# Will this change to a Trainium2 kernel pass its check?

The kernel runs 3 model parts in a row (aimv2, helium, llama1b) on the 8 cores of one Trainium2 chip. It is written with Tile and Bass and kept as a source tree under src/, which a build step joins into one file. The check builds it, runs it in the instruction-level simulator with the race detector on, and compares the outputs with a reference. The source before the change passes.

## The change

~~~diff
--- a/src/helium/loads.py
+++ b/src/helium/loads.py
@@ -11,9 +11,13 @@
 def load_angles(k, b):
     loads = [(raw, raw[:], k.ins[name][:, :].rearrange("(t p) c -> p t c", p=P)) for raw, name in ((b.cosn, "helium_cos"), (b.sinn, "helium_sin"))]
     k.stream.load("load_angles", loads)
+def load_queries(k, b, after):
+    k.stream.load("load_helium_q", rows(k, b, 0)[:1], after=after)
 def load_front(k, b, after):
     low, high = rows(k, b, 0), rows(k, b, 1)
-    k.stream.load("load_helium", [low[1], low[0], low[2], high[1], high[0], high[2]], after=after)
+    k.stream.load("load_helium", [low[1], high[0], low[2]], after=after)
+def load_upper(k, b, after):
+    k.stream.load("load_helium_up", rows(k, b, 1)[1:], after=after)
 def load_back(k, b, after):
     src = k.ins["helium_w_o"][:, :].rearrange("(k p) c -> p k c", p=P)
     k.stream.load("load_helium_o", pieces(b.wo, b.wo[:], src, 8), after=after)
--- a/src/llama1b/loads.py
+++ b/src/llama1b/loads.py
@@ -1,5 +1,5 @@
 from src.common.stream import pieces
-from src.common.types import CORES, P
+from src.common.types import P
 from src.llama1b.config import SEQS
 def load_cache(k, c, which, halves, after):
     src = k.ins[{"k": "llama1b_k_past", "v": "llama1b_v_past"}[which]][:, 0, :, :].rearrange("b (p t) e -> p b t e", p=P)
@@ -8,15 +8,11 @@
     k.stream.load("load_cache", [both[i] for i in halves], after=after)
 def pairs(ap):
     return ap.rearrange("(r p j) c -> p r (j c)", p=P, j=2)
-def queries(k, c, half):
-    r = slice(half * CORES // 2, (half + 1) * CORES // 2)
-    return c.wq, c.wq[:].rearrange("p (r j) c -> p r (j c)", j=2)[:, r, :], pairs(k.ins["llama1b_w_q"][:, :])[:, r, :]
 def load_queries(k, c, after):
-    k.stream.load("load_llama1b", [queries(k, c, 0)], after=after)
+    k.stream.load("load_llama1b", [(c.wq, c.wq[:].rearrange("p (r j) c -> p r (j c)", j=2), pairs(k.ins["llama1b_w_q"][:, :]))], after=after)
 def load_front(k, c, after):
     ins = k.ins
-    loads = [queries(k, c, 1)]
-    loads += [(c.wkv, c.wkv[:, :, i, :, :].rearrange("p r j c -> p r (j c)"), pairs(ins[f"llama1b_w_{name}"][:, :])) for i, name in enumerate("kv")]
+    loads = [(c.wkv, c.wkv[:, :, i, :, :].rearrange("p r j c -> p r (j c)"), pairs(ins[f"llama1b_w_{name}"][:, :])) for i, name in enumerate("kv")]
     for raw, name in ((c.cosn, "cos"), (c.sinn, "sin")):
         loads.append((raw, raw[:], ins[f"llama1b_{name}"][0:1, :].to_broadcast([P, 32])))
     k.stream.load("load_llama1b", loads, after=after)
--- a/src/schedule.py
+++ b/src/schedule.py
@@ -69,19 +69,19 @@
         (scores, a, 1), (a_qkv.products_v, a, (6, 7)), (scores, a, 2), (scores, a, 3), (exponents, a, 1), (values, a),
         (queries, a, 0, 1), (scores, a, 0), (exponents, a, 2),
         (warm, 4, 2), (divide, a, 1), (weights, a, 1), (exponents, a, 3), (warm, 5, 2), (copy, a, 1, dve), (mix, a, 1), (send_mix, a, 1),
+        (h_loads.load_queries, b, [a.mixs[1]]),
         (divide, a, 2), (weights, a, 2), (warm, 6, 1), (copy, a, 2, act), (exponents, a, 0), (mix, a, 2), (send_mix, a, 2),
-        (divide, a, 3), (weights, a, 3), (warm, 5, 2), (copy, a, 3, dve), (mix, a, 3), (send_mix, a, 3),
+        (divide, a, 3), (weights, a, 3), (warm, 5, 2), (copy, a, 3, dve), (mix, a, 3),
         (gains.turn, 4, 2), (divide, a, 0), gain(dve, a.wg, range(1)), (warm, 4, 1),
-        (project, a, 1), (send_x1, a, 1), (weights, a, 0), (copy, a, 0, act), gain(dve, a.wg, range(1, 5)), (warm, 4, 2), (mix, a, 0),
-        (project, a, 2), (send_x1, a, 2), gain(dve, a.wg, range(5, 8)), gain(act, a.wu, range(2)),
-        (project, a, 3), (send_x1, a, 3), (send_mix, a, 0), (h_loads.load_front, b, [a.x1s[3]]), gain(act, a.wu, range(2, 4)), (warm, 4, 6),
+        (project, a, 1), (send_x1, a, 1), (send_mix, a, 3), (weights, a, 0), (copy, a, 0, act), gain(dve, a.wg, range(1, 5)), (warm, 4, 2), (mix, a, 0),
+        (project, a, 2), (send_x1, a, 2), (h_loads.load_front, b, [a.x1s[2]]), gain(dve, a.wg, range(5, 8)), gain(act, a.wu, range(4)), (warm, 4, 6),
         (sq, a, 1, dve), gain(dve, a.wu, range(4, 8)),
         (up, a, 1, 0, range(4)), (sums, a, 1), (roots, a, 1), (up, a, 1, 0, range(4, 8)), (halve, a, 1), (activate, a, 1), (up, a, 1, 1), (multiply, a, 1),
-        (turn, a, 1), (down, a, 1, dve, act), (send_down, a, 1),
+        (turn, a, 1), (down, a, 1, dve, act), (send_down, a, 1), (h_loads.load_upper, b, [a.dns[1]]), (project, a, 3), (send_x1, a, 3), (send_mix, a, 0),
         (sq, a, 2, dve), (up, a, 2, 0), (h_weights.twice, b), (sums, a, 2), (roots, a, 2), scale(dve, 0, range(3)), (halve, a, 2), (activate, a, 2),
         (up, a, 2, 1), (sq, a, 3, act), scale(dve, 0, (3, 4)), (multiply, a, 2), (h_weights.angles, b, (4, 5)), (warm, 2, 3), (turn, a, 2),
         scale(act, 1, range(4)), (project, a, 0), scale(dve, 0, (5, 6, 7)), (warm, 2, 1),
-        (a_fold.run, a, 1), (a_fold.send, a, 1), scale(dve, 1, (5, 6, 7)), (down, a, 2, act, act),
+        (a_fold.run, a, 1), (a_fold.send, a, 1), (h_loads.load_back, b, [a.ys[1]]), (l_loads.load_queries, c, [a.ys[1]]), scale(dve, 1, (5, 6, 7)), (down, a, 2, act, act),
         (send_down, a, 2), scale(act, 1, (4,)), (h_weights.add_up, b, range(4)), (up, a, 3, 0), (sums, a, 3), (roots, a, 3),
         (h_weights.add_up, b, (5, 6, 7, 4)), (halve, a, 3), (activate, a, 3), (up, a, 3, 1), (send_x1, a, 0), (multiply, a, 3), (warm, 7, 1),
     ]
@@ -93,7 +93,7 @@
     swap, values, table, rotate, own = h_qkv.swap, h_qkv.values, h_norm.table, h_qkv.rotate, h_project.own_columns
     mix = lambda t, h: [(h_att.mix, b, t, h), (h_att.send, b, t, h)]
     return [
-        (sq, a, b, 0, act), (h_loads.load_back, b, [a.zR[0]]), (l_loads.load_queries, c, [a.zR[0]]),
+        (sq, a, b, 0, act),
         (products, a, b, 0, 0), (rounded, b, 0, 0), (sums, b, 0), (roots, b, 0), (products, a, b, 0, 1), (swap, b, 0, 0),
         (products, a, b, 0, 2), (rounded, b, 0, 1), (rotate, b, 0, 0), (swap, b, 0, 1), (values, b, 0), (spread, b, 0), (table, b, 0), (rotate, b, 0, 1), (own, a, b, 0),
         (warm, 4, 3),
@@ -101,20 +101,21 @@
         (divide, b, 0, 0), (divide, b, 0, 1), (weights, b, 0, 0, dve), (weights, b, 0, 1, act), (warm, 5, 1), *mix(0, 0), *mix(0, 1), (send_z, a, 2), (turn, a, 3),
         (down, a, 3, dve, act), (a_up.squares, a, 0, act), (up, a, 0, 0), (a_up.sums, a, 0), (a_up.roots, a, 0), (a_up.halve, a, 0), (a_up.activate, a, 0),
         (up, a, 0, 1), (send_down, a, 3), (a_up.multiply, a, 0), (a_fold.all_rows, a, 1, act, 3),
-        (h_project.run, b, 0), (l_loads.load_front, c, [b.mixb[0]]),
-        (sq, a, b, 1, dve), (l_enter.pick, b, c), (l_enter.send, c), (products, a, b, 1, 0), (rounded, b, 1, 0), (sums, b, 1), (roots, b, 1),
+        (h_project.run, b, 0),
+        (sq, a, b, 1, dve), (l_enter.pick, b, c), (l_enter.send, c), (l_loads.load_front, c, [c.xs]), (l_loads.load_cache, c, "k", [0, 1], [c.xs]), (products, a, b, 1, 0), (rounded, b, 1, 0), (sums, b, 1), (roots, b, 1),
         (products, a, b, 1, 1), (swap, b, 1, 0), (products, a, b, 1, 2), (rounded, b, 1, 1), (rotate, b, 1, 0), (swap, b, 1, 1), (values, b, 1),
         (spread, b, 1), (table, b, 1), (rotate, b, 1, 1), (own, a, b, 1), (fold, a, 3), (send_z, a, 3),
         (scores, b, 1, 0), (scores, b, 1, 1), (turn, a, 0), (l_qkv.tables, c),
-        (l_enter.gain, c), (l_loads.load_cache, c, "k", [0, 1], [c.xR]), (l_loads.load_cache, c, "v", [0, 1], [c.xR]), (l_loads.load_back, c, [c.xR]), (exponents, b, 1, 0), (exponents, b, 1, 1),
+        (l_enter.gain, c), (l_loads.load_cache, c, "v", [0, 1], [c.xR]), (l_loads.load_back, c, [c.xR]), (exponents, b, 1, 0), (exponents, b, 1, 1),
         (l_qkv.products, c, 0), (l_enter.sums, c), (l_enter.roots, c), (l_qkv.scale_tables, c), (divide, b, 1, 0), (divide, b, 1, 1),
         (l_qkv.products, c, 1), (l_qkv.rotate, c), (weights, b, 1, 0, act), (weights, b, 1, 1, act), keys[0], keys[1], keys[2], *mix(1, 0), *mix(1, 1),
-        (l_scores.spread, c), keys[3], (sq, a, b, 2, dve), (products, a, b, 2, 0), (rounded, b, 2, 0), (products, a, b, 2, 1), (sums, b, 2), (roots, b, 2),
-        (swap, b, 2, 0), (products, a, b, 2, 2), (rounded, b, 2, 1), (rotate, b, 2, 0), (values, b, 2), (spread, b, 2), (swap, b, 2, 1), (table, b, 2),
+        (l_scores.spread, c), keys[3], (l_scores.scores, c), (l_scores.exponents, c),
+        (sq, a, b, 2, dve), (products, a, b, 2, 0), (rounded, b, 2, 0), (products, a, b, 2, 1), (sums, b, 2), (roots, b, 2), (l_scores.divide, c),
+        (swap, b, 2, 0), (products, a, b, 2, 2), (l_mix.turn, c), (rounded, b, 2, 1), (rotate, b, 2, 0), (values, b, 2), (spread, b, 2), (swap, b, 2, 1), (table, b, 2),
         (rotate, b, 2, 1), (own, a, b, 2),
-        (h_project.send, b, 0), (outputs.store_y0, a, 1), (outputs.store_y1, b, 0), (l_scores.scores, c), (scores, b, 2, 0), (scores, b, 2, 1), (l_scores.exponents, c), (exponents, b, 2, 0), (l_scores.divide, c),
-        (down, a, 0, act, act), (a_fold.turn_rows, a, 2, 1), (send_down, a, 0), (exponents, b, 2, 1), (l_mix.turn, c), (warm, 0, 1), (divide, b, 2, 0),
-        (l_mix.values, c), (weights, b, 2, 0, act), (divide, b, 2, 1), (a_fold.copy_rows, a, 2, dve, 1), (l_mix.lift, c), (l_mix.send, c), *mix(2, 0), (weights, b, 2, 1, dve),
+        (h_project.send, b, 0), (outputs.store_y0, a, 1), (outputs.store_y1, b, 0), (l_mix.values, c), (scores, b, 2, 0), (scores, b, 2, 1), (l_mix.lift, c), (l_mix.send, c), (exponents, b, 2, 0),
+        (down, a, 0, act, act), (a_fold.turn_rows, a, 2, 1), (send_down, a, 0), (exponents, b, 2, 1), (divide, b, 2, 0),
+        (weights, b, 2, 0, act), (divide, b, 2, 1), (a_fold.copy_rows, a, 2, dve, 1), *mix(2, 0), (weights, b, 2, 1, dve),
         (warm, 2, 1), *mix(2, 1), (warm, 2, 1),
         (h_project.run, b, 1), (h_project.send, b, 1), (outputs.store_y0, a, 2),
         (l_project.run, b, c), (outputs.send_y2, c), (fold, a, 0), (h_project.run_first, b, 2), (a_fold.rows, a, 0), (a_fold.send_rows, a, 0),
~~~

## Review

The change moves loads, sends and projections in src/schedule.py, splits the helium weight load and joins the two halves of the llama1b wq load. What is the order in src/schedule.py before the change up to (send_down, a, 1), and which tiles are named as after?

~~~text
$ cat -n src/schedule.py | sed -n '1,80p'
1	from contextlib import ExitStack
2	from src import outputs
3	from src.aimv2 import attention as a_att
4	from src.aimv2 import fold as a_fold
5	from src.aimv2 import loads as a_loads
6	from src.aimv2 import mlp_down as a_down
7	from src.aimv2 import mlp_up as a_up
8	from src.aimv2 import norm as a_norm
9	from src.aimv2 import plan as a_plan
10	from src.aimv2 import project as a_project
11	from src.aimv2 import qkv as a_qkv
12	from src.common import arena, consts, exchange, gains
13	from src.common.core import Core
14	from src.common.play import CUT, play
15	from src.common.warm import warm
16	from src.helium import attention as h_att
17	from src.helium import loads as h_loads
18	from src.helium import norm as h_norm
19	from src.helium import plan as h_plan
20	from src.helium import project as h_project
21	from src.helium import qkv as h_qkv
22	from src.helium import weights as h_weights
23	from src.llama1b import cache as l_cache
24	from src.llama1b import enter as l_enter
25	from src.llama1b import loads as l_loads
26	from src.llama1b import mix as l_mix
27	from src.llama1b import plan as l_plan
28	from src.llama1b import project as l_project
29	from src.llama1b import qkv as l_qkv
30	from src.llama1b import scores as l_scores
31	def run(tc, ins, outs):
32	    with ExitStack() as stack:
33	        k = Core(tc, ins, outs, stack)
34	        a = a_plan.Plan(k.arena)
35	        b = h_plan.Plan(k.arena, a.receive_end)
36	        c = l_plan.Plan(k.arena, b.work_end, b.receive_end)
37	        k.gains = gains.Gains(k.arena, k.consts.end, arena.CONSTS_END)
38	        with exchange.opened(tc, a.received + b.received + c.received, 32) as k.exchange, tc.manual_schedule():
39	            play(k, "enter", enter(k, a, b, c))
40	            play(k, "aimv2", aimv2(k, a, b, c))
41	            play(k, "helium", helium(k, a, b, c))
42	def enter(k, a, b, c):
43	    dve = k.dve
44	    turn, copy, squares = a_norm.turn, a_norm.copy, a_norm.squares
45	    return [
46	        (a_loads.load_entry, a),
47	        (consts.first,), (warm, 7, 3), CUT,
48	        (consts.rest,), (h_weights.constants, b), CUT,
49	        (a_loads.load_mlp, a), (h_loads.load_angles, b),
50	        (warm, 7, 4), (turn, a, 0), (copy, a, 0, dve), (squares, a, 0), (warm, 7, 3), CUT,
51	        (gains.turn, 7, 1), (warm, 7, 1), CUT,
52	        (turn, a, 1), (copy, a, 1, dve), (squares, a, 1), (turn, a, 2), (copy, a, 2, dve), (squares, a, 2), (warm, 7, 1),
53	        (turn, a, 3), (copy, a, 3, dve), (squares, a, 3), (warm, 7, 4), (a_norm.roots, a),
54	        (a_loads.load_index,), (a_loads.load_own, a),
55	    ]
56	def aimv2(k, a, b, c):
57	    act, dve = k.act, k.dve
58	    scores, exponents, copy, mix, send_mix = a_att.scores, a_att.exponents, a_att.copy, a_att.mix, a_att.send
59	    divide, weights = a_att.divide, a_att.weights
60	    project, send_x1 = a_project.run, a_project.send
61	    gain = lambda lane, w, tiles: (a_up.gains, a, lane, w, tiles)
62	    scale = lambda lane, half, tiles: (h_weights.scale, b, lane, half, tiles)
63	    sq, up, sums, roots = a_up.squares, a_up.products, a_up.sums, a_up.roots
64	    halve, activate, multiply, turn, down, send_down = a_up.halve, a_up.activate, a_up.multiply, a_up.turn, a_down.run, a_down.send
65	    queries, keys, values = a_qkv.copy_queries, a_qkv.copy_keys, a_qkv.copy_values
66	    return [
67	        (a_qkv.gains_qk, a), (a_qkv.gains_v, a), (a_norm.diagonals, a), (a_qkv.products_qk, a),
68	        (a_qkv.products_v, a, range(6)), (queries, a, 1, 1), (keys, a), (queries, a, 2, 2),
69	        (scores, a, 1), (a_qkv.products_v, a, (6, 7)), (scores, a, 2), (scores, a, 3), (exponents, a, 1), (values, a),
70	        (queries, a, 0, 1), (scores, a, 0), (exponents, a, 2),
71	        (warm, 4, 2), (divide, a, 1), (weights, a, 1), (exponents, a, 3), (warm, 5, 2), (copy, a, 1, dve), (mix, a, 1), (send_mix, a, 1),
72	        (divide, a, 2), (weights, a, 2), (warm, 6, 1), (copy, a, 2, act), (exponents, a, 0), (mix, a, 2), (send_mix, a, 2),
73	        (divide, a, 3), (weights, a, 3), (warm, 5, 2), (copy, a, 3, dve), (mix, a, 3), (send_mix, a, 3),
74	        (gains.turn, 4, 2), (divide, a, 0), gain(dve, a.wg, range(1)), (warm, 4, 1),
75	        (project, a, 1), (send_x1, a, 1), (weights, a, 0), (copy, a, 0, act), gain(dve, a.wg, range(1, 5)), (warm, 4, 2), (mix, a, 0),
76	        (project, a, 2), (send_x1, a, 2), gain(dve, a.wg, range(5, 8)), gain(act, a.wu, range(2)),
77	        (project, a, 3), (send_x1, a, 3), (send_mix, a, 0), (h_loads.load_front, b, [a.x1s[3]]), gain(act, a.wu, range(2, 4)), (warm, 4, 6),
78	        (sq, a, 1, dve), gain(dve, a.wu, range(4, 8)),
79	        (up, a, 1, 0, range(4)), (sums, a, 1), (roots, a, 1), (up, a, 1, 0, range(4, 8)), (halve, a, 1), (activate, a, 1), (up, a, 1, 1), (multiply, a, 1),
80	        (turn, a, 1), (down, a, 1, dve, act), (send_down, a, 1),
~~~

Memory placement decides which overlaps the moved loads can hit. Which regions does src/common/arena.py define?

~~~text
$ cat -n src/common/arena.py | sed -n '1,50p'
1	from types import SimpleNamespace
2	from src.common.types import BF16, F32, P
3	SLAB = 207 * 1024
4	BANKS = 8
5	K = 1024
6	ENTRY, ENTRY_KEYS, ENTRY_END = 0, 16 * K, 24 * K
7	WEIGHTS1, WEIGHTS1_END = 24 * K, 49 * K
8	WORK1, WORK1_END = 49 * K, 88 * K
9	SOFTMAX1 = WORK1
10	HEADS1 = WORK1 + 8 * K
11	HIDDEN1, HIDDEN1_END = WORK1 + 12 * K, WORK1 + 12 * K + 7040
12	DOWN1 = WORK1_END - 11 * K
13	WEIGHTS2, WEIGHTS2_END = 88 * K, 112 * K
14	TWIN2, TWIN2_END = WEIGHTS2 + 8 * K, WEIGHTS2 + 16 * K
15	WORK2, WORK2_END = 112 * K, 132 * K
16	CONSTS, CONSTS_END = 132 * K, 136 * K
17	RECEIVE, RECEIVE_END = 136 * K, 206 * K
18	assert RECEIVE_END <= SLAB
19	AIMV2 = SimpleNamespace(
20	    rows=(0, 1, 2, 3), q=4, k=5, v=6, table=7,
21	    scores=(0, 1, 2, 3), weights=(4, 7), mix=(5, 6), project=(7, 1, 2, 3),
22	    gate=(4, 4, 6, 4), up=(5, 5, 7, 5), hidden=(0, 1), third=(4, 4, 6, 4), down=((6, 7), (2, 3), (2, 3), (2, 3)),
23	    fold=(2, 6, 2, 2), out=(2, 3, 3, 3),
24	)
25	HELIUM = SimpleNamespace(
26	    norm=(1, 0), raw=((6, 7), (6, 7), (4, 5)), swapped=(4, 5, 7), scores=((6, 7), (6, 7), (4, 5)), weights=(0, 1), project=(2, 5), halves=(7, 6),
27	)
28	LLAMA1B = SimpleNamespace(chain=3, qkv=2, past=2, values=2, keys=(6, 4, 5, 2))
29	class Arena:
30	    def __init__(self, nc, stack):
31	        self.nc = nc
32	        self.slab = stack.enter_context(nc.sbuf_tensor("slab", [P, SLAB // 2], BF16))
33	        self.base = nc.sbuf_base - SLAB
34	        self.bank = [stack.enter_context(nc.psum_tensor(f"bank{i}", [P, 512], F32)) for i in range(BANKS)]
35	        self.used = {}
36	    def place(self, name, shape, dtype, at, end=SLAB):
37	        size = 2 if dtype == BF16 else 4
38	        for n in shape[1:]:
39	            size *= n
40	        assert at % 64 == 0 and at + size <= end, (name, at, size, end)
41	        tensor = self.nc.alloc_sbuf_tensor_at(name, list(shape), dtype, offset=self.base + at)
42	        self.used[name] = (at, at + size)
43	        return tensor, -(-(at + size) // 64) * 64
44	    def lay(self, places, at, end, prefix=""):
45	        out = {}
46	        for name, (shape, dtype) in places.items():
47	            out[name], at = self.place(prefix + name, shape, dtype, at, end)
48	        return out, at
49	def wide(bank):
50	    return bank.bitcast(BF16)
~~~

The helium tiles loaded by the moved calls are placed in src/helium/plan.py. Which regions do they fill?

~~~text
$ cat -n src/helium/plan.py | sed -n '1,53p'
1	from src.common import arena
2	from src.common.places import Places, per
3	from src.common.types import BF16, CORES, F32, P
4	from src.helium.config import COLUMNS, HEADS, KT, OUT, OUT_KT, TILES
5	WEIGHTS = {
6	    "wqkv": ([P, KT, COLUMNS], BF16),
7	    "wtwin": ([P, KT, COLUMNS], BF16),
8	    "wo": ([P, OUT_KT, OUT], BF16),
9	}
10	WORK = {
11	    "cosn": ([P, TILES, 64], BF16),
12	    "sinn": ([P, TILES, 64], BF16),
13	    "twice": ([P, 2, TILES, 64, 2], BF16),
14	    "angles": ([P, 2, TILES * P], BF16),
15	    "onesf": ([P, P], F32),
16	    "qkT": ([P, HEADS + 1, TILES * P], BF16),
17	    "v": ([P, TILES, P], BF16),
18	    **per(TILES, "zown", [P, 2, P], BF16),
19	    **per(TILES, "diag", [P, P], F32),
20	    **per(2, "qkb", [P, 3 * P], BF16),
21	    **per(TILES, "mixsa", [P, P], BF16),
22	    **per(TILES, "mixsb", [P, P], BF16),
23	    **per(TILES - 1, "ys", [P, OUT], BF16),
24	    **per(2, "half", [P, P], BF16),
25	    **per(TILES, "mean", [P, 1], F32),
26	    **per(TILES, "r", [P, 1], F32),
27	    **per(TILES, "rq", [P, 1], F32),
28	    **per(TILES * HEADS, "shift", [P, 1], F32),
29	    **per(TILES * HEADS, "nmax", [P, 1], F32),
30	    **per(TILES * HEADS, "rsum", [P, 1], F32),
31	    **per(TILES * HEADS, "rinv", [P, 1], F32),
32	}
33	SOFTMAX = {**per(3, "P", [P, TILES * P], BF16), **per(3, "PT", [P, TILES, P], BF16)}
34	FOURTH = {"P3": ([P, TILES * P], BF16), "PT3": ([P, TILES, P], BF16)}
35	SQUARES = per(2, "sq", [P, KT, P], BF16)
36	ROTARY = {"turnA": ([P, 3, P], F32), "turnB": ([P, 3, P], F32)}
37	KEYS = {"turnK": ([P, P], F32)}
38	RECEIVE = {
39	    **per(TILES, "mixa", [P, CORES, P], BF16),
40	    **per(TILES, "mixb", [P, CORES, P], BF16),
41	    **per(TILES - 1, "yN", [P, CORES, OUT], BF16),
42	    **per(2, "halfN", [P, CORES, P], BF16),
43	}
44	class Plan(Places):
45	    def __init__(self, arena_, receive_at):
46	        super().__init__(arena_, "h_")
47	        self.at = {}
48	        self.lay(WEIGHTS, arena.WEIGHTS2, arena.WEIGHTS2_END)
49	        self.work_end = self.lay({**WORK, **KEYS}, arena.WORK2, arena.WORK2_END)
50	        self.lay(ROTARY, self.lay(SOFTMAX, arena.SOFTMAX1, arena.HEADS1), arena.HEADS1)
51	        self.lay(FOURTH, arena.WEIGHTS1 + 6 * arena.K, arena.WEIGHTS1 + 8 * arena.K)
52	        self.lay(SQUARES, arena.HEADS1, arena.HIDDEN1)
53	        self.receive_end = self.receive(RECEIVE, receive_at, arena.RECEIVE_END)
~~~

The llama1b weight tiles are placed in src/llama1b/plan.py. Which regions do wq, wkv and the caches cover?

~~~text
$ cat -n src/llama1b/plan.py | sed -n '1,56p'
1	from src.common import arena
2	from src.common.places import Places, per
3	from src.common.types import BF16, CORES, F32, P
4	from src.llama1b.config import GROUP, HEAD, HEADS, KT, OUT, PAIRS, PAST, QUARTERS, ROWS, SEQS, TILES
5	CACHE = {
6	    **per(2, "kc", [P, SEQS // 2, TILES, HEAD], BF16),
7	    "keysT": ([P, PAIRS, PAST], BF16),
8	    "vc": ([P, SEQS, TILES, HEAD], BF16),
9	}
10	FRONT_A = {"wq": ([P, KT, HEADS * HEAD], BF16)}
11	FRONT_B = {"wkv": ([P, CORES, 2, 2, HEAD], BF16)}
12	BACK = {"wo": ([P, KT, OUT], BF16)}
13	EARLY = {
14	    "cosn": ([P, 32], BF16),
15	    "sinn": ([P, 32], BF16),
16	    "xs": ([P, 2, SEQS], BF16),
17	    "ownT": ([SEQS, QUARTERS, P], BF16),
18	    "mixq": ([P, QUARTERS, HEAD], BF16),
19	    "trigr": ([P, 2, 2, 32], F32),
20	}
21	TURN_A = {"turnA": ([P, HEADS + 1, HEAD], F32), "vnew": ([SEQS, HEAD], BF16)}
22	TURN_B = {"turnB": ([P, HEADS + 1, HEAD], F32), "knew": ([P, SEQS], BF16)}
23	TURNED = {"turned": ([P, HEADS + 1, HEAD], BF16)}
24	SPREAD = {
25	    "spread": ([P, PAIRS * GROUP], BF16),
26	    "trig": ([P, 2, 2, 32], F32),
27	    "vparts": ([P, HEAD], BF16),
28	}
29	TAIL = {
30	    "sq": ([P, KT, SEQS], BF16),
31	    "xg": ([P, KT, GROUP], BF16),
32	    "weights": ([P, PAST + SEQS], BF16),
33	    "weightsT": ([P, TILES, ROWS], BF16),
34	    "mixs": ([P, 2, SEQS], BF16),
35	    "ys": ([SEQS, OUT], BF16),
36	    "mean": ([P, 1], F32),
37	    "r": ([P, 1], F32),
38	    "nmax": ([P, 3], F32),
39	    "rsum": ([P, 3], F32),
40	    "rinv": ([P, 1], F32),
41	}
42	RECEIVE = {"xR": ([P, CORES, 2, SEQS], BF16), "mixR": ([P, CORES, 2, SEQS], BF16), "yN": ([SEQS, CORES, OUT], BF16)}
43	class Plan(Places):
44	    def __init__(self, arena_, work_at, receive_at):
45	        super().__init__(arena_, "l_")
46	        self.at = {}
47	        self.lay(CACHE, arena.ENTRY, arena.ENTRY_END)
48	        self.lay(FRONT_A, arena.TWIN2, arena.TWIN2_END)
49	        self.lay(SPREAD, self.lay(FRONT_B, arena.WEIGHTS1, arena.WEIGHTS1 + 4 * arena.K), arena.WEIGHTS1 + 6 * arena.K)
50	        self.lay(BACK, arena.RECEIVE, arena.RECEIVE + 8 * arena.K)
51	        self.lay(EARLY, work_at, arena.WORK2_END)
52	        rows = arena.HIDDEN1
53	        self.lay(TURN_A, rows, rows + 1408)
54	        self.lay(TURN_B, rows + 2 * 1408, rows + 3 * 1408)
55	        self.lay(TURNED, rows + 4 * 1408, rows + 4 * 1408 + 704)
56	        self.lay(TAIL, self.receive(RECEIVE, receive_at, arena.RECEIVE_END), arena.SLAB)
~~~

The plans place l_wq at TWIN2 (96K to 104K), inside the 88K to 112K range of helium weights. Does add_up in src/helium/weights.py read wtwin after the moved load?

~~~text
$ cat -n src/helium/weights.py | sed -n '1,43p'
1	from src.common.types import ACT, ALU, P
2	from src.helium.config import GAIN, TILES
3	def scale(k, b, lane, half, tiles):
4	    tensor = (b.wqkv, b.wtwin)[half]
5	    k.take(lane, "gains2")
6	    for i in tiles:
7	        w, column = tensor[:, i, :], GAIN + 8 * half + i
8	        g = k.consts.gains2[:, column : column + 1]
9	        if lane is k.act:
10	            n = lane.add(k.nc.scalar.activation(w, w, ACT.Copy, scale=g))
11	        else:
12	            n = lane.add(k.nc.vector.tensor_scalar(w, w, g, None, ALU.mult))
13	        b.at["scaled", half, i] = n
14	    lane.over(tensor)
15	def add_up(k, b, tiles):
16	    for i in tiles:
17	        k.dve.wait(b.at.get(("scaled", 0, i)), b.at["scaled", 1, i])
18	        b.at["added", i] = k.dve.add(k.nc.vector.tensor_tensor(b.wqkv[:, i, :], b.wqkv[:, i, :], b.wtwin[:, i, :], ALU.add))
19	    k.dve.over(b.wqkv, b.wtwin)
20	def twice(k, b):
21	    for i, raw in enumerate((b.cosn, b.sinn)):
22	        for s in range(2):
23	            n = k.pool.add(k.nc.gpsimd.tensor_copy(b.twice[:, i, :, :, s], raw[:]))
24	    b.at["twice"] = n
25	    k.pool.over(b.cosn, b.sinn, b.twice)
26	def angles(k, b, numbers):
27	    nc = k.nc
28	    k.pe.wait(b.at["twice"])
29	    for i, number in enumerate(numbers):
30	        bank = k.bank[number]
31	        k.take(k.pe, number)
32	        for t in range(TILES):
33	            source = b.twice[:, i, t, :, :].rearrange("p i s -> p (i s)")
34	            inst = nc.tensor.matmul(bank[:, t * P : (t + 1) * P], source, k.consts.ident[:], start=t == 0, stop=t == TILES - 1)
35	        n = k.pe.add(inst)
36	        k.pe.over(b.twice)
37	        k.act.wait(n)
38	        n = k.act.add(nc.scalar.copy(b.angles[:, i, :], bank[:, 0 : TILES * P]))
39	        k.give(n, number, "angles")
40	        k.act.over(bank, b.angles)
41	def constants(k, b):
42	    k.pool.add(k.nc.gpsimd.memset(b.onesf[:], 1.0))
43	    k.pool.over(b.onesf)
~~~

weights.py lines 3 to 19 show scale on both weights before add_up, which reads wtwin. Plans put l_wq and h_wtwin both from 96K if wqkv takes 8K, while new line 84 loads wq before the last scale steps and both add_up steps of wtwin. What do KT, COLUMNS and HEADS hold in src/helium/config.py?

~~~text
$ grep -rnE '^(KT|COLUMNS|HEADS|HEAD|HIDDEN|TILES|OUT_KT|OUT|SEQS|CORES|P|PAIRS|PAST)\b.*=|^[A-Z_, ]+ = ' src/helium/config.py
1:TOKENS, HEAD, HEADS = 384, 128, 2
2:TILES = TOKENS // 128
3:KT = 8
4:OUT = 256
5:OUT_KT = 16
6:COLUMNS = 512
7:EPS = 1e-06
8:SCALE = 0.088388348
9:GAIN = 0
10:STAT = 1
~~~

The same sizes are needed on the llama1b side. What do KT, HEADS and HEAD hold in src/llama1b/config.py?

~~~text
$ grep -rnE = src/llama1b/config.py
1:SEQS, WIDTH, HEAD, HEADS, PAST = 16, 2048, 64, 4, 512
2:KT = 16
3:TILES = PAST // 128
4:PAIRS = SEQS // 2
5:QUARTERS = 4
6:COLUMNS = (HEADS + 2) * HEAD
7:ROWS = SEQS * HEADS
8:GROUPS, GROUP = 4, 32
9:OUT = 256
10:EPS = 1e-06
11:SCALE = 0.125
12:GAIN = 16
13:STAT = 2
~~~

The configs give wqkv and wtwin 8 x 512 x 2 = 8192 bytes each, and l_wq 16 x 256 x 2 = 8192, so wtwin and l_wq fill the same 96K to 104K. The class of the failure depends on how the simulator treats overlapping tensors made with alloc_sbuf_tensor_at. Where do docs speak of reading memory that belongs to another tensor?

~~~text
$ grep -rnE 'alloc_sbuf_tensor_at|another tensor|overlap|uninit|unwritten|stale' docs
(library or docs, not printed)
~~~

The docs grep pointed to docs/trainium-docs/programming-models/02-tile.md lines 154 to 160 on aliases and done lists. How does Tile order aliased tensors?

~~~text
$ cat -n docs/trainium-docs/programming-models/02-tile.md | sed -n '140,180p'
(library or docs, not printed)
~~~

Section merging matters as well. The change removes the load between h_project.run of tile 0 and l_enter.pick, so both fall in one section. Which tiles does pick read, and does it wait on marks?

~~~text
$ cat -n src/llama1b/enter.py | sed -n '1,46p'
1	from src.common import consts, norms
2	from src.common.arena import LLAMA1B
3	from src.common.types import ALU, CORES, P
4	from src.llama1b.config import EPS, GAIN, KT, SEQS, STAT
5	BANK = LLAMA1B.chain
6	def pick(k, b, c):
7	    nc, bank = k.nc, k.bank[BANK]
8	    k.take(k.pe, BANK)
9	    k.pe.wait(b.at["projected", 0])
10	    for j in range(2):
11	        columns = b.ys[0][:].rearrange("t (p j) -> t j p", j=2)[:, j, :]
12	        inst = nc.tensor.matmul(bank[:, j * SEQS : (j + 1) * SEQS], columns, k.consts.pick[:], start=True, stop=True)
13	    n = k.pe.add(inst)
14	    k.pe.over(b.ys[0])
15	    k.act.wait(n)
16	    k.give(k.act.add(nc.scalar.copy(c.xs[:], bank[:, 0 : 2 * SEQS].rearrange("p (j c) -> p j c", j=2))), BANK)
17	    k.act.over(bank, c.xs)
18	def send(k, c):
19	    k.exchange.gather(c.xR[:], c.xs[:], "R p j c -> S p R j c")
20	def gain(k, c):
21	    columns = k.consts.gains2[:, GAIN : GAIN + KT].rearrange("p (j r) -> p r j", j=2).unsqueeze(3).to_broadcast([P, CORES, 2, SEQS])
22	    out = c.xg[:].rearrange("p (r j) b -> p r j b", j=2)[:, :, :, 0:SEQS]
23	    k.take(k.dve, "llama tables")
24	    c.at["gained"] = k.dve.add(k.nc.vector.tensor_tensor(out, c.xR[:], columns, ALU.mult))
25	    k.dve.over(c.xg)
26	    x = c.xR[:].rearrange("p r j c -> p (r j) c")
27	    c.at["squared"] = k.dve.add(k.nc.vector.tensor_tensor(c.sq[:], x, x, ALU.mult))
28	    k.dve.over(c.xR, c.sq)
29	def sums(k, c):
30	    bank = k.bank[BANK]
31	    k.take(k.pe, BANK)
32	    k.pe.wait(c.at["squared"])
33	    squares = c.sq[:].rearrange("p j b -> p (j b)")
34	    c.at["summed"] = k.pe.add(k.nc.tensor.matmul(bank[:, 0 : KT * SEQS], k.consts.ones[:], squares, start=True, stop=True))
35	    k.pe.over(c.sq, bank)
36	def roots(k, c):
37	    bank = k.bank[BANK]
38	    own = k.consts.means[:].unsqueeze(1).to_broadcast([P, KT, SEQS])
39	    k.dve.wait(c.at["summed"])
40	    squares = bank[:, 0 : KT * SEQS].rearrange("p (j b) -> p j b", j=KT)
41	    n = k.dve.add(k.nc.vector.scalar_tensor_tensor(c.sq[:], squares, EPS / KT / consts.STAT[STAT], own, ALU.add, ALU.mult, accum_out=c.mean[:]))
42	    k.give(n, BANK)
43	    k.dve.over(bank, c.sq)
44	    k.pool.wait(n)
45	    c.at["rooted"] = k.pool.add(norms.inverse_root(k, c.r[:], c.mean[:]))
46	    k.pool.over(c.mean, c.r)
~~~

A wait would not restore overwritten contents; enter.py line 9 waits on a mark inside a section. Where does the library tie written SBUF bytes to a tensor name?

~~~text
$ grep -rnE '(read|reads|reading)[^.]{0,60}(never written|not written|uninit|alias|other tensor|another (tensor|tile))|check_(alias|stale|uninit|owner)[a-z_]*|UninitializedRead|StaleRead|OverwrittenRead' lib/concourse
(library or docs, not printed)
~~~

The grep pointed to lib/concourse/bass_interp_rust.pyi lines 453 to 465, which describe the setting check_uninitialized_reads. weights.py lines 12 and 18 use wtwin. Does the stub qualify this for a write through one hand-placed tensor and a read through its alias?

~~~text
$ cat -n lib/concourse/bass_interp_rust.pyi | sed -n '446,475p'
(library or docs, not printed)
~~~

The stub, lines 461 to 463, describes a setting that is on by default and is switched off where a run does not test its data values: while it is on, reading unwritten bytes or those of another tensor raises. These lines state no exception for aliases. l_wq and h_wtwin share 96K to 104K, and the new order loads wq before scale of tiles 5, 6, 7, 4 and add_up. Does the check stop with a bad read of wtwin?

## Verdict

1. The change moves l_loads.load_queries from the helium list (old line 96, after zR[0]) to aimv2 line 84, after ys[1], and loads all of wq there.
2. arena.py places TWIN2 at 96K to 104K. wqkv takes 8 x 512 x 2 = 8192 bytes from 88K, so wtwin fills 96K to 104K; wq, 16 x 256 x 2 = 8192, fills the same bytes.
3. Before, scale(half 1) and add_up (old lines 83 to 86) stood ahead of the wq load. Now scale(dve, 1, (5, 6, 7)), scale(act, 1, (4,)) and both add_up steps follow it. weights.py line 12 reads wtwin in place; line 18 reads it again.
4. In the new order wtwin is likely read after wq has overwritten it. With the check of the simulator stub, lines 461 to 463, on (its default), such a read raises. This weighs most and likely fires.
5. Merged section of h_project.run and l_enter.pick: enter.py line 9 waits for projected, which closes it.
6. Open, weighed low: the cache k load over entry tiles.

Forecast: bad read.

## The check

~~~text
tile_stack_aimv2_helium_llama1b.py: 45 modules, 1727 lines
E   concourse.bass_interp.WorkerFailure: Worker process crashed during simulation: 2 (exit code 1), 3 (exit code 1), 4 (exit code 1), 5 (exit code 1), 6 (exit code 1), 7 (exit code 1), 8 (exit code 1)
E   Worker 2 raised RuntimeError: Attempt to read data for sbuf tensor timed_kernel/h_wtwin_223 (id: 136) accessed memory that's potentially conflicting with
E     - timed_kernel/l_wq_310 (debug: Some(OpDebugInfo(OpDebugInfoData { op_name: None, tensorizer_id: None, filename: Some("tile_stack_aimv2_helium_llama1b.py"), lineno: Some(56), bass_funcname: Some("common_arena__Arena.place"), kernel_name: Some("test_tile_stack_aimv2_helium_llama1b:timed_kernel"), 
E    [len(self.mem_ids) = 257]
E   caused by RuntimeError: in instruction I-1226: OpDebugInfo(OpDebugInfoData { op_name: None, tensorizer_id: None, filename: Some("tile_stack_aimv2_helium_llama1b.py"), lineno: Some(1193), bass_funcname: Some("helium_weights__scale"), kernel_name: Some("test_tile_stack_aimv2_helium_llama1b:timed_kernel"), 
E   (The other workers' errors are in this exception's `raised`, and on stderr.)
1 failed
~~~

## Finding the cause

The check stops with a bad read of wtwin: scale (I-1226) reads h_wtwin_223 after bytes went to l_wq_310, in the printed message of worker 2; workers 2 to 8 are listed as crashed. How do the changed aimv2 lines stand in src/schedule.py, and where is the first section boundary after the last add_up?

~~~text
$ cat -n src/schedule.py | sed -n '66,97p'
66	    return [
67	        (a_qkv.gains_qk, a), (a_qkv.gains_v, a), (a_norm.diagonals, a), (a_qkv.products_qk, a),
68	        (a_qkv.products_v, a, range(6)), (queries, a, 1, 1), (keys, a), (queries, a, 2, 2),
69	        (scores, a, 1), (a_qkv.products_v, a, (6, 7)), (scores, a, 2), (scores, a, 3), (exponents, a, 1), (values, a),
70	        (queries, a, 0, 1), (scores, a, 0), (exponents, a, 2),
71	        (warm, 4, 2), (divide, a, 1), (weights, a, 1), (exponents, a, 3), (warm, 5, 2), (copy, a, 1, dve), (mix, a, 1), (send_mix, a, 1),
72	        (h_loads.load_queries, b, [a.mixs[1]]),
73	        (divide, a, 2), (weights, a, 2), (warm, 6, 1), (copy, a, 2, act), (exponents, a, 0), (mix, a, 2), (send_mix, a, 2),
74	        (divide, a, 3), (weights, a, 3), (warm, 5, 2), (copy, a, 3, dve), (mix, a, 3),
75	        (gains.turn, 4, 2), (divide, a, 0), gain(dve, a.wg, range(1)), (warm, 4, 1),
76	        (project, a, 1), (send_x1, a, 1), (send_mix, a, 3), (weights, a, 0), (copy, a, 0, act), gain(dve, a.wg, range(1, 5)), (warm, 4, 2), (mix, a, 0),
77	        (project, a, 2), (send_x1, a, 2), (h_loads.load_front, b, [a.x1s[2]]), gain(dve, a.wg, range(5, 8)), gain(act, a.wu, range(4)), (warm, 4, 6),
78	        (sq, a, 1, dve), gain(dve, a.wu, range(4, 8)),
79	        (up, a, 1, 0, range(4)), (sums, a, 1), (roots, a, 1), (up, a, 1, 0, range(4, 8)), (halve, a, 1), (activate, a, 1), (up, a, 1, 1), (multiply, a, 1),
80	        (turn, a, 1), (down, a, 1, dve, act), (send_down, a, 1), (h_loads.load_upper, b, [a.dns[1]]), (project, a, 3), (send_x1, a, 3), (send_mix, a, 0),
81	        (sq, a, 2, dve), (up, a, 2, 0), (h_weights.twice, b), (sums, a, 2), (roots, a, 2), scale(dve, 0, range(3)), (halve, a, 2), (activate, a, 2),
82	        (up, a, 2, 1), (sq, a, 3, act), scale(dve, 0, (3, 4)), (multiply, a, 2), (h_weights.angles, b, (4, 5)), (warm, 2, 3), (turn, a, 2),
83	        scale(act, 1, range(4)), (project, a, 0), scale(dve, 0, (5, 6, 7)), (warm, 2, 1),
84	        (a_fold.run, a, 1), (a_fold.send, a, 1), (h_loads.load_back, b, [a.ys[1]]), (l_loads.load_queries, c, [a.ys[1]]), scale(dve, 1, (5, 6, 7)), (down, a, 2, act, act),
85	        (send_down, a, 2), scale(act, 1, (4,)), (h_weights.add_up, b, range(4)), (up, a, 3, 0), (sums, a, 3), (roots, a, 3),
86	        (h_weights.add_up, b, (5, 6, 7, 4)), (halve, a, 3), (activate, a, 3), (up, a, 3, 1), (send_x1, a, 0), (multiply, a, 3), (warm, 7, 1),
87	    ]
88	def helium(k, a, b, c):
89	    act, dve = k.act, k.dve
90	    scores, exponents, divide, weights, keys = h_att.scores, h_att.exponents, h_att.divide, h_att.weights, l_cache.steps(k, c)
91	    up, turn, down, send_down, fold, send_z = a_up.products, a_up.turn, a_down.run, a_down.send, a_fold.run, a_fold.send
92	    sq, products, sums, roots, rounded, spread = h_norm.squares, h_qkv.products, h_norm.sums, h_norm.roots, h_qkv.rounded, h_norm.spread
93	    swap, values, table, rotate, own = h_qkv.swap, h_qkv.values, h_norm.table, h_qkv.rotate, h_project.own_columns
94	    mix = lambda t, h: [(h_att.mix, b, t, h), (h_att.send, b, t, h)]
95	    return [
96	        (sq, a, b, 0, act),
97	        (products, a, b, 0, 0), (rounded, b, 0, 0), (sums, b, 0), (roots, b, 0), (products, a, b, 0, 1), (swap, b, 0, 0),
~~~

Do the scores of src/helium/attention.py list their bank for the section boundary?

~~~text
$ cat -n src/helium/attention.py | sed -n '1,39p'
1	from src.common import attention
2	from src.common.arena import HELIUM
3	from src.common.types import P
4	from src.helium.config import HEADS
5	def slot(t, h):
6	    return (t * HEADS + h) % 4
7	def scores(k, b, t, h):
8	    nc, number, i, keys = k.nc, HELIUM.scores[t][h], t * HEADS + h, (t + 1) * P
9	    bank = k.bank[number]
10	    k.take(k.pe, number)
11	    k.pe.wait(b.at["rotated", t])
12	    nc.tensor.matmul(bank[:, 0:keys], b.qkT[:, h, t * P : keys], b.qkT[:, HEADS, 0:keys], start=True, stop=False)
13	    b.at["scored", i] = k.pe.add(nc.tensor.matmul(bank[:, t * P : keys], k.consts.ident[:], k.consts.causal[:], start=False, stop=True))
14	    k.pe.over(b.qkT, bank)
15	def exponents(k, b, t, h):
16	    number, i, keys = HELIUM.scores[t][h], t * HEADS + h, (t + 1) * P
17	    k.take(k.act, ("P", slot(t, h)))
18	    scale = (b.rq[t], b.at["scale", t], b.shift[i])
19	    b.at["powered", i] = attention.exponents(k, number, keys, b.nmax[i], b.P[slot(t, h)], b.rsum[i], b.at["scored", i], scale)
20	    k.act.over(b.rq[t])
21	def divide(k, b, t, h):
22	    i = t * HEADS + h
23	    b.at["divided", i] = attention.divide(k, (t + 1) * P, b.P[slot(t, h)], b.rsum[i], b.rinv[i], b.at["powered", i])
24	def weights(k, b, t, h, lane):
25	    number, i, keys, s = HELIUM.weights[h], t * HEADS + h, (t + 1) * P, slot(t, h)
26	    n = attention.turn(k, number, keys, b.P[s], b.at.get(("divided", i)))
27	    k.give(n, ("P", s))
28	    k.take(lane, ("PT", s))
29	    b.at["copied", i] = attention.copy(k, number, keys, b.PT[s], n, lane)
30	def mix(k, b, t, h):
31	    number, i, s = HELIUM.scores[t][h], t * HEADS + h, slot(t, h)
32	    bank = k.bank[number]
33	    n = attention.mix(k, number, (t + 1) * P, b.v, b.PT[s], b.at["copied", i], b.at["scaled", t])
34	    k.give(n, ("PT", s))
35	    k.act.wait(n)
36	    k.give(k.act.add(k.nc.scalar.copy((b.mixsa, b.mixsb)[h][t][:], bank[:, 0:P])), number)
37	    k.act.over(bank, (b.mixsa, b.mixsb)[h][t])
38	def send(k, b, t, h):
39	    k.exchange.gather((b.mixa, b.mixb)[h][t][:], (b.mixsa, b.mixsb)[h][t][:], "R p c -> S p R c")
~~~

The llama1b cache keys use banks 6, 4, 5, 2 per arena.py line 28. Does src/llama1b/cache.py return each bank?

~~~text
$ cat -n src/llama1b/cache.py | sed -n '1,22p'
1	from src.common.arena import LLAMA1B, wide
2	from src.common.types import P
3	from src.llama1b.config import HEAD, PAIRS, SEQS, TILES
4	BANKS = LLAMA1B.keys
5	def turn(k, c, first, number, lane, copy):
6	    nc, bank, half = k.nc, k.bank[number], c.kc[first // (PAIRS // 2)]
7	    k.take(k.pe, number)
8	    out = wide(bank)[:].rearrange("p (j t c) -> p j t c", j=2, t=TILES)
9	    for j in range(2):
10	        for t in range(TILES):
11	            for s in range(2):
12	                keys = half[:, (2 * (first + j) + s) % (SEQS // 2), t, :]
13	                inst = nc.tensor.transpose(out[s * HEAD : (s + 1) * HEAD, j, t, :], keys, k.consts.ident[:])
14	    n = k.pe.add(inst)
15	    k.pe.over(half)
16	    lane.wait(n)
17	    dst = c.keysT[:, first : first + 2, :].rearrange("p j (t c) -> p j t c", t=TILES)
18	    c.at["keys", first] = k.give(lane.add(copy(dst, out)), number)
19	    lane.over(bank, c.keysT)
20	def steps(k, c):
21	    act, dve = (k.act, k.nc.scalar.copy), (k.dve, k.nc.vector.tensor_copy)
22	    return [(turn, c, 2 * i, BANKS[i], *(act, act, act, dve)[i]) for i in range(4)]
~~~

The schedule shows that (send_x1, a, 0) on line 86 is the first send after the last add_up, so a section ends there anyway; helium attention.py line 14 lists the scores bank, and cache.py line 18 gives its banks back. The patch moves the wq load behind that send. Does the kernel pass then?

The message names a read of h_wtwin_223 in helium_weights__scale whose bytes had last been written through l_wq_310. src/llama1b/plan.py lays l_wq at TWIN2, the range 96K to 104K in arena.py, and wtwin, laid behind 8192 bytes of wqkv from 88K, fills that range too. The change put (l_loads.load_queries, c, [a.ys[1]]) on schedule.py line 84, ahead of scale(dve, 1, (5, 6, 7)) on the same line, scale(act, 1, (4,)) on line 85 and the two add_up steps on lines 85 and 86, all of which read wtwin. In this order the DMA overwrites wtwin first, and scale then reads bytes written through l_wq. Before the change the load stood in the helium list, after the last add_up.

~~~diff
--- a/src/schedule.py
+++ b/src/schedule.py
@@ -81,9 +81,9 @@
         (sq, a, 2, dve), (up, a, 2, 0), (h_weights.twice, b), (sums, a, 2), (roots, a, 2), scale(dve, 0, range(3)), (halve, a, 2), (activate, a, 2),
         (up, a, 2, 1), (sq, a, 3, act), scale(dve, 0, (3, 4)), (multiply, a, 2), (h_weights.angles, b, (4, 5)), (warm, 2, 3), (turn, a, 2),
         scale(act, 1, range(4)), (project, a, 0), scale(dve, 0, (5, 6, 7)), (warm, 2, 1),
-        (a_fold.run, a, 1), (a_fold.send, a, 1), (h_loads.load_back, b, [a.ys[1]]), (l_loads.load_queries, c, [a.ys[1]]), scale(dve, 1, (5, 6, 7)), (down, a, 2, act, act),
+        (a_fold.run, a, 1), (a_fold.send, a, 1), (h_loads.load_back, b, [a.ys[1]]), scale(dve, 1, (5, 6, 7)), (down, a, 2, act, act),
         (send_down, a, 2), scale(act, 1, (4,)), (h_weights.add_up, b, range(4)), (up, a, 3, 0), (sums, a, 3), (roots, a, 3),
-        (h_weights.add_up, b, (5, 6, 7, 4)), (halve, a, 3), (activate, a, 3), (up, a, 3, 1), (send_x1, a, 0), (multiply, a, 3), (warm, 7, 1),
+        (h_weights.add_up, b, (5, 6, 7, 4)), (halve, a, 3), (activate, a, 3), (up, a, 3, 1), (send_x1, a, 0), (l_loads.load_queries, c, [a.ys[1]]), (multiply, a, 3), (warm, 7, 1),
     ]
 def helium(k, a, b, c):
     act, dve = k.act, k.dve
~~~

The build likely succeeds and the bad read of wtwin should be gone, since the wq load now follows every use of wtwin in program order. The check likely passes; the least certain part is the cache k load now behind c.xs.

~~~text
tile_stack_aimv2_helium_llama1b.py: 45 modules, 1727 lines
Relative error of output 0 in the simulator: 3.684e-03
Relative error of output 1 in the simulator: 6.046e-03
Relative error of output 2 in the simulator: 7.646e-03
1 passed
~~~

The fix was run again with one part left out at a time (lines of the changed kernel):
- src/schedule.py:84: needed; without it: E   concourse.bass_interp.WorkerFailure: Worker process crashed during simulation: 1 (exit code 1), 2 (exit code 1), 3 (exit code 1), 4 (exit code 1), 5 (exit code 1), 6 (exit code 1), 7 (exit code 1)
- src/schedule.py:86: needed; without it: E   concourse.bass_interp.WorkerFailure: Worker process crashed during simulation: 1 (exit code 1), 3 (exit code 1), 4 (exit code 1), 6 (exit code 1), 7 (exit code 1), 8 (exit code 1)

## Why

The change placed the llama1b load_queries on line 84 of src/schedule.py, ahead of scale(dve, 1, (5, 6, 7)), scale(act, 1, (4,)) and both add_up steps. src/llama1b/plan.py lays l_wq at TWIN2, 96K to 104K, and h_wtwin, laid behind the 8192 bytes of wqkv from 88K, fills the same bytes. The load thus wrote over wtwin while it was still needed: worker 2 stopped in helium_weights__scale, on a read of h_wtwin_223 that conflicted with l_wq_310. With the load moved behind (send_x1, a, 0) on line 86 and the rest of the change kept, the check passed. In these runs the wq load failed when listed before the remaining scale and add_up steps of wtwin, and held when listed after the last of them, as in the source before the change.

Read before the verdict: src/schedule.py:1-80, src/common/arena.py:1-50, src/helium/plan.py:1-53, src/llama1b/plan.py:1-56, src/helium/weights.py:1-43, docs/trainium-docs/programming-models/02-tile.md:140-180, src/llama1b/enter.py:1-46, lib/concourse/bass_interp_rust.pyi:446-475.
